# Will this change to a Trainium2 kernel pass its check?

The kernel runs 3 model parts in a row (fnetl, yuan, dsdec) on the 8 cores of one Trainium2 chip. It is written with Tile and Bass and kept as a source tree under src/, which a build step joins into one file. The check builds it, runs it in the instruction-level simulator with the race detector on, and compares the outputs with a reference. The source before the change passes.

## The change

~~~diff
--- a/src/common/constants.py
+++ b/src/common/constants.py
@@ -29,12 +29,10 @@
     at, blocks = VECTORS[name]
     return kit.arena["VEC"][:, at + first : at + first + (blocks if count is None else count)]
 def start_tables(kit, engine):
-    a = kit.arena
+    a, ins, rows = kit.arena, kit.ins, kit.arena["VECR"]
     table = kit.nc.inline_tensor(tables(), name="tables")
-    kit.stream.start(Load("IDF", a["IDF"], a["IDF"][:], table[:, 0:128]), engine)
-    kit.stream.start(Load("TABF", a["TABF"], a["TABF"][:], table[:, 128:640]), engine)
-def start_vectors(kit, engine):
-    ins, rows = kit.ins, kit.arena["VECR"]
+    kit.stream.start(Load("IDF", a["IDF"], a["IDF"][:], table[:, 0:128]))
+    loads = [Load("TABF", a["TABF"], a["TABF"][:], table[:, 128:640])]
     for name, (at, blocks) in VECTORS.items():
         src = ins[name]
         if name in ("dsdec_cos", "dsdec_sin"):
@@ -42,19 +40,20 @@
             dst = rows[at : at + 1, :].rearrange("a (r w) -> a r w", r=4)
         else:
             src, dst = src[:].rearrange("(r w) -> r w", w=128), rows[at : at + blocks, :]
-        kit.stream.start(Load(name, rows, dst, src), engine)
+        loads.append(Load(name, rows, dst, src))
+    kit.stream.aside(engine, loads)
 def cast_tables(kit):
     nc, dve, a, hold = kit.nc, kit.dve, kit.arena, kit.stream.hold
     hold(nc.vector, "IDF")
     identity = dve.tick(nc.vector.tensor_copy(a["CB"][:, :128], a["IDF"][:]))
     nc.vector.memset(a["ONES_B"][:], 1.0)
     nc.vector.memset(a["EPS"][:], 1e-6)
-    hold(nc.vector, "TABF")
-    dve.tick(nc.vector.tensor_copy(a["CB"][:, 128:640], a["TABF"][:]))
     return identity
 def turn_vectors(kit, bank):
     nc, pe, dve, a = kit.nc, kit.pe, kit.dve, kit.arena
-    kit.stream.hold(nc.tensor, *VECTORS)
+    kit.stream.hold(nc.vector, "TABF")
+    nc.vector.tensor_copy(a["CB"][:, 128:640], a["TABF"][:])
+    kit.stream.hold(nc.tensor, "TABF")
     turned = a.bank(bank, ROWS, dtype=mybir.dt.bfloat16)
     pe.hold(nc.vector, pe.tick(nc.tensor.transpose(turned, a["VECR"][:ROWS, :], a["CB"][:ROWS, :ROWS])))
     return dve.tick(nc.vector.tensor_copy(a["VEC"][:, :ROWS], turned))
--- a/src/common/exchange.py
+++ b/src/common/exchange.py
@@ -2,13 +2,15 @@
 class Exchange:
     def __init__(self, tc):
         self.tc = tc
-    def _send(self, src, dst, watched, **form):
-        with self.tc.collective(replica_groups=CORES, shared_outs=[watched], sems=1) as cc:
-            (arrived,) = cc.sems
-            step = cc.remote_dma_broadcast_einops(dst, src, remote_sem=arrived, **form)
-            cc.wait_inc(arrived, step, acquire=[watched])
-    def gather(self, src, dst, pattern="R p f -> S p R f"):
-        self._send(src, dst, dst, repeat=pattern)
-    def scatter(self, src, dst, pattern="R p S f -> S p R f"):
-        self._send(src, dst, dst, rearrange=pattern)
+    def _send(self, parts, **form):
+        with self.tc.collective(replica_groups=CORES, shared_outs=[dst for _, dst in parts], sems=len(parts)) as cc:
+            steps = [
+                cc.remote_dma_broadcast_einops(dst, src, remote_sem=arrived, **form) for (src, dst), arrived in zip(parts, cc.sems)
+            ]
+            for (_, dst), arrived, step in zip(parts, cc.sems, steps):
+                cc.wait_inc(arrived, step, acquire=[dst])
+    def gather(self, *parts, pattern="R p f -> S p R f"):
+        self._send(parts, repeat=pattern)
+    def scatter(self, *parts, pattern="R p S f -> S p R f"):
+        self._send(parts, rearrange=pattern)
 
--- a/src/common/stream.py
+++ b/src/common/stream.py
@@ -12,8 +12,9 @@
         self.turn = 0
         self.section = None
         self.pending, self.tickets = [], {}
+        self.side, self.side_count = tc.alloc_semaphore("stream_side"), 0
     def enter(self, section):
-        self.section, self.counts = section, [0] * RING
+        self.section, self.counts, self.side_count = section, [0] * RING, 0
     def plan(self, *lists):
         for loads in lists:
             self.pending += loads
@@ -26,8 +27,15 @@
             load = self.pending.pop(0)
             size -= kilobytes(load)
             self.start(load)
-    def start(self, load, engine=None):
-        engine = engine or self.nc.sync
+    def aside(self, engine, loads):
+        for load in loads:
+            engine.dma_start(load.dst, load.src).then_inc(self.side, 16)
+        self.side_count += 16 * len(loads)
+        for load in loads:
+            self.section.at(self.side, self.side_count, (load.target,))
+            self.tickets[load.key] = [Ticket(self.section, self.side, self.side_count)]
+    def start(self, load):
+        engine = self.nc.sync
         i = self.turn % RING
         self.turn += 1
         if self.counts[i]:
--- a/src/fnetl/stage_rows.py
+++ b/src/fnetl/stage_rows.py
@@ -7,8 +7,6 @@
     nc, a, pe, act, dve = kit.nc, kit.arena, kit.pe, kit.act, kit.dve
     with kit.section("fnetl_rows") as s:
         constants.start_tables(kit, nc.scalar)
-        kit.stream.feed(until="X4")
-        constants.start_vectors(kit, nc.scalar)
         kit.stream.feed(until="WQ")
         nc.scalar.preload_act_table_set(norm.TABLES)
         identity = constants.cast_tables(kit)
--- a/src/schedule.py
+++ b/src/schedule.py
@@ -25,14 +25,12 @@
     dsdec(kit)
     assert not kit.stream.pending, kit.stream.pending[0].key
 def gather_halves(kit, name):
-    for part in range(2):
-        kit.exchange.gather(flat(kit.arena[f"{name}{part}"]), kit.arena[f"IN{part}"][:])
+    kit.exchange.gather(*((flat(kit.arena[f"{name}{part}"]), kit.arena[f"IN{part}"][:]) for part in range(2)))
 def scatter_parts(kit):
-    for part in range(2):
-        kit.exchange.scatter(kit.arena[f"OUT{part}"][:], kit.arena[f"IN{part}"][:])
+    kit.exchange.scatter(*((kit.arena[f"OUT{part}"][:], kit.arena[f"IN{part}"][:]) for part in range(2)))
 def send_rows(kit, rows, out, count, width):
     whole = kit.nc.dram_tensor(f"rows_{width}", [8 * count, width], mybir.dt.bfloat16)
-    kit.exchange.gather(rows[:count, :], whole[:, :], "R p f -> S (R p) f")
+    kit.exchange.gather((rows[:count, :], whole[:, :]), pattern="R p f -> S (R p) f")
     kit.nc.sync.dma_start(out[:, :], whole[:, :])
 def fnetl(kit):
     nc, a = kit.nc, kit.arena
@@ -46,7 +44,7 @@
     stage_norm.run(kit)
 def yuan(kit):
     a = kit.arena
-    kit.exchange.gather(flat(a["ZN"]), a["GZ"][:])
+    kit.exchange.gather((flat(a["ZN"]), a["GZ"][:]))
     prepare.turn_angles(kit, 0)
     send_rows(kit, a["Y0R"], kit.outs[0], 80, 1024)
     stage_attention.run(kit)
@@ -59,21 +57,21 @@
     stage_finish.run(kit)
 def dsdec(kit):
     nc, a, exchange = kit.nc, kit.arena, kit.exchange
-    exchange.gather(flat(a["Y1X"]), a["GX"][:])
+    exchange.gather((flat(a["Y1X"]), a["GX"][:]))
     m3s_key_rows(kit)
     stage_cache.turn_sequence(kit, 1)
     send_rows(kit, a["Y1R"], kit.outs[1], 40, 2048)
     stage_queries.run(kit)
-    exchange.scatter(a["QS"][:], a["GQ"][:])
+    exchange.scatter((a["QS"][:], a["GQ"][:]))
     stage_cache.turn_sequence(kit, 2)
     with kit.section("dsdec_weights"):
         kit.stream.feed(until="WD3")
     stage_attend.run(kit)
-    exchange.scatter(a["CS"][:], a["GC"][:])
+    exchange.scatter((a["CS"][:], a["GC"][:]))
     stage_out.run(kit)
-    exchange.gather(flat(a["OS"]), a["GO"][:])
+    exchange.gather((flat(a["OS"]), a["GO"][:]))
     dsdec_ffn.run(kit)
-    exchange.gather(flat(a["FS"]), a["GF"][:])
+    exchange.gather((flat(a["FS"]), a["GF"][:]))
     dsdec_finish.run(kit)
     nc.sync.dma_start(kit.outs[2][:, :], a["Y2R"][:24, :])
 def m3s_key_rows(kit):
~~~

## Review

The diff adds a semaphore stream_side and a method aside, and changes start, in src/common/stream.py. This read of that file is to find out how tickets, hold, feed and the ring counts work before the change, and which later wait uses a ticket's count.

~~~text
$ cat -n src/common/stream.py | sed -n '1,75p'
1	from collections import namedtuple
2	RING = 8
3	Load = namedtuple("Load", "key target dst src")
4	Ticket = namedtuple("Ticket", "section sem value")
5	def kilobytes(load):
6	    return load.dst.free_nbytes() / 1024
7	class Stream:
8	    def __init__(self, tc):
9	        self.nc = tc.nc
10	        self.sems = [tc.alloc_semaphore(f"stream_{i}") for i in range(RING)]
11	        self.counts = [0] * RING
12	        self.turn = 0
13	        self.section = None
14	        self.pending, self.tickets = [], {}
15	    def enter(self, section):
16	        self.section, self.counts = section, [0] * RING
17	    def plan(self, *lists):
18	        for loads in lists:
19	            self.pending += loads
20	    def feed(self, size=None, *, until=None, after=None):
21	        if after:
22	            after[0].hold(self.nc.sync, after[1])
23	        if until:
24	            size = sum(map(kilobytes, self.pending[: 1 + max(i for i, x in enumerate(self.pending) if x.key == until)]))
25	        while self.pending and size >= kilobytes(self.pending[0]) - 0.01:
26	            load = self.pending.pop(0)
27	            size -= kilobytes(load)
28	            self.start(load)
29	    def start(self, load, engine=None):
30	        engine = engine or self.nc.sync
31	        i = self.turn % RING
32	        self.turn += 1
33	        if self.counts[i]:
34	            engine.wait_ge(self.sems[i], self.counts[i])
35	        engine.dma_start(load.dst, load.src).then_inc(self.sems[i], 16)
36	        self.counts[i] += 16
37	        self.section.at(self.sems[i], self.counts[i], (load.target,))
38	        self.tickets.setdefault(load.key, []).append(Ticket(self.section, self.sems[i], self.counts[i]))
39	    def hold(self, engine, *keys):
40	        for ticket in (t for key in keys for t in self.tickets[key]):
41	            if ticket.section is self.section:
42	                engine.wait_ge(ticket.sem, ticket.value)
~~~

The printed lines show that hold waits on a ticket's semaphore and value, and waits solely when the ticket's section is the current one. The diff touches src/fnetl/stage_rows.py. This read is to find out where turn_vectors runs in relation to cast_tables, and which instructions there stand between the two or use CB beyond column 128.

~~~text
$ cat -n src/fnetl/stage_rows.py | sed -n '1,60p'
1	from concourse import mybir
2	from src.common import constants, norm
3	from src.common.constants import vec
4	from src.fnetl import dft
5	MULT = mybir.AluOpType.mult
6	def run(kit):
7	    nc, a, pe, act, dve = kit.nc, kit.arena, kit.pe, kit.act, kit.dve
8	    with kit.section("fnetl_rows") as s:
9	        constants.start_tables(kit, nc.scalar)
10	        kit.stream.feed(until="X4")
11	        constants.start_vectors(kit, nc.scalar)
12	        kit.stream.feed(until="WQ")
13	        nc.scalar.preload_act_table_set(norm.TABLES)
14	        identity = constants.cast_tables(kit)
15	        full = dft.own_sums(kit, identity, lambda: constants.turn_vectors(kit, 0))
16	        banks = [a.bank(b, 320) for b in dft.V_BANKS]
17	        dve.chain()
18	        count, rate = norm.centered(kit, full, banks, [a.bank(6, 80), a.bank(7, 80)], vec(kit, "fnetl_g_a0"))
19	        act.hold(nc.vector, count)
20	        dve.chain()
21	        for h in range(2):
22	            out = a[f"X1B{h}"]
23	            dve.tick(nc.vector.tensor_tensor(out[:], a["CV"][:, 4 * h : 4 * h + 4, :], norm.over(rate, 4), MULT))
24	            s.ends(dve, out)
25	        s.ends(pe, *a.get("CB", "CT", "CTT", "X", "XO", "CD", "SD", "PT", "VECR", "VB", "SQ", "ONES_B"))
26	        s.ends(act, *a.get("PT", "VB", "VS", "CV", "SQ", "LNR", "EPS"))
27	        s.ends(dve, *a.get("IDF", "CB", "TABF", "VEC", "ONES_B", "EPS", "CTT", "PT", "VB", "VS", "CV", "LNR"))
28	        s.ends_all(pe, act, dve)
~~~

src/fnetl/stage_rows.py passes turn_vectors as a callback to dft.own_sums at line 15, after cast_tables at line 14; where the callback fires is not shown there. This read of src/fnetl/dft.py, imported at line 4, is to find out what runs before and after the callback, and which instructions read CB columns 128 to 640.

~~~text
$ cat -n src/fnetl/dft.py | sed -n '1,60p'
1	from concourse import mybir
2	from src.fnetl.config import KD, KT, ROWS
3	BANK_OF = {m: (1 + m // 3, 160 * (m % 3)) for m in range(KD)}
4	V_BANKS = (4, 5)
5	def own_sums(kit, identity, meanwhile):
6	    nc, a, pe, act, dve, hold = kit.nc, kit.arena, kit.pe, kit.act, kit.dve, kit.stream.hold
7	    ident, ctt, pt = a["CB"], a["CTT"], a["PT"]
8	    dve.hold(nc.tensor, identity)
9	    hold(nc.tensor, "CT0", "CT1")
10	    turned = a.bank(0, 800, dtype=mybir.dt.bfloat16)
11	    for i in range(KT):
12	        for c in range(2):
13	            at = 80 * (2 * i + c)
14	            ins = nc.tensor.transpose(turned[:, at : at + 80], a["CT"][:80, c, 128 * i : 128 * i + 128], ident[:80, :80])
15	    pe.hold(nc.vector, pe.tick(ins))
16	    ct_ready = dve.tick(nc.vector.tensor_copy(ctt[:].rearrange("p i t -> p (i t)"), turned))
17	    dve.hold(nc.tensor, ct_ready)
18	    full = {}
19	    for i in range(KT):
20	        hold(nc.tensor, f"X{i}")
21	        for m in range(KD):
22	            bank, at = BANK_OF[m]
23	            ins = nc.tensor.matmul(
24	                a.bank(bank, 160, at=at), a["X"][:, i, 128 * m : 128 * m + 128], ctt[:, i, :],
25	                start=i == 0 and m % 3 == 0, stop=i == KT - 1, skip_group_check=True,
26	            )
27	            if i == KT - 1 and (m % 3 == 2 or m == KD - 1):
28	                full[bank] = pe.tick(ins)
29	    ready = {}
30	    for bank, count in full.items():
31	        line, engine = (act, nc.scalar) if bank % 2 else (dve, nc.vector)
32	        first, blocks = 3 * (bank - 1), min(3, KD - 3 * (bank - 1))
33	        both = a.bank(bank, 160 * blocks).rearrange("p (m c t) -> p m c t", m=blocks, c=2)
34	        pe.hold(engine, count)
35	        if line is act:
36	            nc.scalar.copy(pt[:, first : first + blocks, 0, :], both[:, :, 0, :])
37	            ins = nc.scalar.mul(pt[:, first : first + blocks, 1, :], both[:, :, 1, :], -1.0)
38	        else:
39	            nc.vector.tensor_copy(pt[:, first : first + blocks, 0, :], both[:, :, 0, :])
40	            ins = nc.vector.tensor_scalar_mul(pt[:, first : first + blocks, 1, :], both[:, :, 1, :], -1.0)
41	        ready[bank] = (line, line.tick(ins))
42	    meanwhile()
43	    def value(m):
44	        return a.bank(V_BANKS[m // 4], ROWS, at=ROWS * (m % 4))
45	    for m in range(KD):
46	        nc.tensor.matmul(
47	            value(m), a["XO"][:80, 128 * m : 128 * m + 128], ident[:80, :80], start=m % 4 == 0, stop=False, skip_group_check=True
48	        )
49	    for k in range(KD):
50	        if k % 3 == 0:
51	            line, count = ready[BANK_OF[k][0]]
52	            line.hold(nc.tensor, count)
53	        for c, place in enumerate(("CD", "SD")):
54	            hold(nc.tensor, f"{place}{k}")
55	            last = k == KD - 1 and c == 1
56	            for m in range(KD):
57	                ins = nc.tensor.matmul(
58	                    value(m), a[place][:, k, 128 * m : 128 * m + 128], pt[:, k, c, :], start=False, stop=last, skip_group_check=True
59	                )
60	                if last and m % 4 == 3:
~~~

In src/fnetl/dft.py the callback fires at line 42, after each core's CT and X work; lines 1 to 60 read CB as ident with 80 columns at most. Hazards so far: a stream_side count that survives a section, a lost VECR or TABF wait, IN and OUT parts overlapping in the merged collectives. What do enter, at and ends do in src/common/section.py, the likely home of kit.section?

~~~text
$ cat -n src/common/section.py | sed -n '1,60p'
1	class Section:
2	    def __init__(self, kit, name):
3	        self.kit, self.done = kit, {}
4	        self.guard = kit.tc.tile_critical(name=name, done=self.done)
5	    def __enter__(self):
6	        for line in self.kit.lines:
7	            line.n = 0
8	        self.kit.arena.touched.clear()
9	        self.kit.stream.enter(self)
10	        self.guard.__enter__()
11	        return self
12	    def ends(self, line, *tensors):
13	        self.at(line.sem, line.n, tensors)
14	    def ends_all(self, *lines):
15	        for line in lines:
16	            self.ends(line, *(self.kit.arena.banks[i] for i in sorted(self.kit.arena.touched)))
17	    def at(self, sem, value, tensors):
18	        self.done.setdefault((sem, value), []).extend(t[:] for t in tensors)
19	    def __exit__(self, *exc):
20	        for line in self.kit.lines:
21	            if line.n:
22	                self.at(line.sem, line.n, ())
23	        return self.guard.__exit__(*exc)
~~~

Section lines show that enter resets the counts and that done maps each semaphore and value to tensors, handed to tile_critical at line 4; nothing there clears a semaphore. The reset of side_count rests on tile_critical. Where does lib/concourse define tile_critical, its done argument and any clearing of semaphores?

~~~text
$ grep -rnE 'def tile_critical|def collective|def remote_dma_broadcast_einops|def wait_inc|class .*Critical|def sem_clear|def alloc_semaphore' lib/concourse
(library or docs, not printed)
~~~

The same section lines leave open where the arena places memory. The diff merges the gathers into IN0 and IN1 and the scatters from OUT0 and OUT1 to IN0 and IN1. Which lines of src/ place or use IN0, IN1, OUT0, OUT1, VECR, TABF, IDF, and call gather_halves or scatter_parts?

~~~text
$ grep -rnE '"IN[01]"|IN\{|"OUT[01]"|OUT\{|VECR|TABF|IDF|gather_halves|scatter_parts' src
src/schedule.py:27:def gather_halves(kit, name):
src/schedule.py:29:        kit.exchange.gather(flat(kit.arena[f"{name}{part}"]), kit.arena[f"IN{part}"][:])
src/schedule.py:30:def scatter_parts(kit):
src/schedule.py:32:        kit.exchange.scatter(kit.arena[f"OUT{part}"][:], kit.arena[f"IN{part}"][:])
src/schedule.py:42:    gather_halves(kit, "X1B")
src/schedule.py:45:    scatter_parts(kit)
src/schedule.py:53:    scatter_parts(kit)
src/schedule.py:55:    gather_halves(kit, "H2T")
src/schedule.py:57:    scatter_parts(kit)
src/common/evacuate.py:18:            s.ends(kit.act, a[f"OUT{m // per_part}"])
src/common/evacuate.py:19:            s.ends(kit.dve, a[f"OUT{m // per_part}"])
src/common/constants.py:34:    kit.stream.start(Load("IDF", a["IDF"], a["IDF"][:], table[:, 0:128]), engine)
src/common/constants.py:35:    kit.stream.start(Load("TABF", a["TABF"], a["TABF"][:], table[:, 128:640]), engine)
src/common/constants.py:37:    ins, rows = kit.ins, kit.arena["VECR"]
src/common/constants.py:48:    hold(nc.vector, "IDF")
src/common/constants.py:49:    identity = dve.tick(nc.vector.tensor_copy(a["CB"][:, :128], a["IDF"][:]))
src/common/constants.py:52:    hold(nc.vector, "TABF")
src/common/constants.py:53:    dve.tick(nc.vector.tensor_copy(a["CB"][:, 128:640], a["TABF"][:]))
src/common/constants.py:59:    pe.hold(nc.vector, pe.tick(nc.tensor.transpose(turned, a["VECR"][:ROWS, :], a["CB"][:ROWS, :ROWS])))
src/common/plan.py:16:    "IDF": ("K", 1536, (128, 128), f32),
src/common/plan.py:31:    "TABF": ("C", 8768, (128, 512), f32),
src/common/plan.py:32:    "VECR": ("C", 11328, (128, 128), bf),
src/common/plan.py:37:    "OUT0": ("E", 0, (128, 8, 320), bf),
src/common/plan.py:38:    "OUT1": ("E", 5120, (128, 8, 320), bf),
src/common/plan.py:39:    "IN0": ("E", 10240, (128, 8, 320), bf),
src/common/plan.py:40:    "IN1": ("E", 15360, (128, 8, 320), bf),
src/common/fold.py:3:    return kit.arena[f"OUT{part}"][:].rearrange("p s (m t) -> p s m t", m=blocks)
src/common/fold.py:6:    got, out = a[f"IN{part}"], a.bank(bank, cols)
src/common/fold.py:8:        identity = a["CB"][:, :128] if before.dtype == mybir.dt.bfloat16 else a["IDF"][:]
src/fnetl/stage_rows.py:25:        s.ends(pe, *a.get("CB", "CT", "CTT", "X", "XO", "CD", "SD", "PT", "VECR", "VB", "SQ", "ONES_B"))
src/fnetl/stage_rows.py:27:        s.ends(dve, *a.get("IDF", "CB", "TABF", "VEC", "ONES_B", "EPS", "CTT", "PT", "VB", "VS", "CV", "LNR"))
src/fnetl/stage_ffn.py:34:        got = a[f"IN{part}"][:].rearrange("p r (k t) -> p r k t", k=4)
src/fnetl/stage_ffn.py:73:            s.ends(act, a[f"OUT{m // 4}"])
src/fnetl/stage_ffn.py:74:            s.ends(dve, a[f"OUT{m // 4}"])
src/fnetl/stage_ffn.py:88:        s.ends(pe, *a.get("IN0", "IN1", "WU1", "BAB"))
src/fnetl/stage_norm.py:32:        s.ends(pe, *a.get("CB", "IDF", "X1R", "IN0", "IN1", "VB", "SQ", "SQ2", "ONES_B", "Y0T"))
src/yuan/stage_ffn.py:9:        parts = [a[f"IN{part}"][:].rearrange("p r (k t) -> p r k t", k=KD // 2) for part in range(2)]
src/yuan/stage_ffn.py:36:        s.ends(pe, *a.get("IN0", "IN1", "WG", "WU"))
src/yuan/stage_finish.py:22:        s.ends(pe, *a.get("IN0", "IN1", "X2", "Y1T", "CB", "IDF"))
src/yuan/stage_norm.py:33:        s.ends(pe, *a.get("IN0", "IN1", "Y0T", "SQ2", "ONES_B", "CB"))
~~~

The second result places OUT0 and OUT1 at E 0 and 5120 and IN0 and IN1 at E 10240 and 15360; the first put tile_critical in lib/concourse/tile_rust.pyi line 849 and collective in tile.py line 2266. TABF at C 8768 and VECR at C 11328 lie in src/common/plan.py. Which tiles there share bytes with TABF, VECR, IDF or the exchange tiles?

~~~text
$ cat -n src/common/plan.py | sed -n '1,80p'
1	from concourse import mybir
2	bf, f32 = mybir.dt.bfloat16, mybir.dt.float32
3	REGIONS = {
4	    "K": 7168,
5	    "A": 44032,
6	    "B": 32768,
7	    "C": 24576,
8	    "D": 16384,
9	    "F": 27648,
10	    "H": 14336,
11	    "E": 45056,
12	}
13	PLACES = {
14	    "CB": ("K", 0, (128, 640), bf),
15	    "ONES_B": ("K", 1280, (128, 128), bf),
16	    "IDF": ("K", 1536, (128, 128), f32),
17	    "VEC": ("K", 2048, (128, 114), f32),
18	    "EPS": ("K", 2528, (128, 1), f32),
19	    "COS2": ("K", 2560, (128, 320), bf),
20	    "SIN2": ("K", 3200, (128, 320), bf),
21	    "M3": ("K", 3840, (128, 128), bf),
22	    "STAT": ("K", 4096, (128, 64), f32),
23	    "LNR": ("K", 4352, (128, 160), f32),
24	    "X": ("A", 0, (128, 5, 1024), bf),
25	    "CD": ("A", 10240, (128, 8, 1024), bf),
26	    "SD": ("A", 26624, (128, 8, 1024), bf),
27	    "CT": ("C", 0, (128, 2, 640), bf),
28	    "CTT": ("C", 2560, (128, 5, 160), bf),
29	    "PT": ("C", 4160, (128, 8, 2, 80), bf),
30	    "XO": ("C", 6720, (128, 1024), bf),
31	    "TABF": ("C", 8768, (128, 512), f32),
32	    "VECR": ("C", 11328, (128, 128), bf),
33	    "CSN": ("C", 11584, (128, 2, 3, 128), bf),
34	    "Y0R": ("C", 13120, (128, 1024), bf),
35	    "WU1": ("D", 0, (128, 8, 512), bf),
36	    "WD1": ("D", 8192, (128, 4, 1024), bf),
37	    "OUT0": ("E", 0, (128, 8, 320), bf),
38	    "OUT1": ("E", 5120, (128, 8, 320), bf),
39	    "IN0": ("E", 10240, (128, 8, 320), bf),
40	    "IN1": ("E", 15360, (128, 8, 320), bf),
41	    "VS": ("E", 20480, (128, 8, 80), f32),
42	    "VB": ("E", 37120, (128, 8, 80), bf),
43	    "CV": ("E", 23040, (128, 8, 80), f32),
44	    "SQ": ("E", 25600, (128, 8, 80), bf),
45	    "X1B0": ("E", 26880, (128, 4, 80), bf),
46	    "X1B1": ("E", 27520, (128, 4, 80), bf),
47	    "X1R": ("E", 28160, (128, 8, 80), f32),
48	    "H1": ("E", 30720, (128, 4, 640), bf),
49	    "FOLD": ("H", 0, (128, 4, 256), f32),
50	    "BAB": ("E", 21760, (128, 8), bf),
51	    "Y0T": ("E", 35840, (128, 8, 80), bf),
52	    "WG": ("A", 0, (128, 16, 688), bf),
53	    "WU": ("A", 22016, (128, 16, 688), bf),
54	    "WQ": ("B", 0, (128, 16, 256), bf),
55	    "WK": ("B", 8192, (128, 16, 256), bf),
56	    "WV": ("B", 16384, (128, 16, 256), bf),
57	    "WO": ("B", 24576, (128, 2, 2048), bf),
58	    "WDN": ("C", 0, (128, 6, 2048), bf),
59	    "GZ": ("E", 10240, (128, 8, 320), bf),
60	    "GZC": ("E", 15360, (128, 8, 320), bf),
61	    "ZN": ("E", 20480, (128, 8, 40), bf),
62	    "AB": ("E", 21120, (128, 2, 2, 320), bf),
63	    "H2T0": ("E", 21120, (128, 8, 40), bf),
64	    "H2T1": ("E", 21760, (128, 8, 40), bf),
65	    "QK": ("E", 23680, (128, 4, 320), bf),
66	    "Y1T": ("E", 23680, (128, 16, 40), bf),
67	    "V": ("E", 26240, (128, 3, 256), bf),
68	    "P": ("E", 27776, (128, 2, 3, 320), bf),
69	    "HID": ("E", 27776, (128, 6, 320), bf),
70	    "Y1R": ("E", 27776, (128, 2048), bf),
71	    "PTT": ("E", 31616, (128, 2, 3, 320), bf),
72	    "SG": ("E", 31872, (128, 2, 320), f32),
73	    "MIX": ("E", 37120, (128, 2, 320), bf),
74	    "X2": ("E", 38400, (128, 16, 40), f32),
75	    "HT": ("E", 40960, (128, 16, 40), f32),
76	    "SQ2": ("E", 43520, (128, 16, 40), bf),
77	    "WG3": ("A", 0, (128, 16, 684), bf),
78	    "WU3": ("A", 21888, (128, 16, 684), bf),
79	    "LATT": ("B", 0, (128, 4, 3, 1024), bf),
80	    "ROTT": ("B", 24576, (128, 3, 1024), bf),
~~~

The plan lines place TABF in C 8768 to 10816, VECR in 11328 to 11584, XO in 6720 to 8768, IN0 and IN1 in E 10240 to 20480, with OUT0 and OUT1 below 10240, so these stand apart. Which lines of src/ read CB past column 128, call the changed functions start, start_vectors, gather or scatter, or use VECTORS?

~~~text
$ grep -rnE '"CB"|stream\.start|start_vectors|start_tables|cast_tables|turn_vectors|\.gather\(|\.scatter\(|VECTORS|alloc_semaphore|^    "[a-z0-9_]+": \(' src
src/schedule.py:29:        kit.exchange.gather(flat(kit.arena[f"{name}{part}"]), kit.arena[f"IN{part}"][:])
src/schedule.py:32:        kit.exchange.scatter(kit.arena[f"OUT{part}"][:], kit.arena[f"IN{part}"][:])
src/schedule.py:35:    kit.exchange.gather(rows[:count, :], whole[:, :], "R p f -> S (R p) f")
src/schedule.py:49:    kit.exchange.gather(flat(a["ZN"]), a["GZ"][:])
src/schedule.py:62:    exchange.gather(flat(a["Y1X"]), a["GX"][:])
src/schedule.py:67:    exchange.scatter(a["QS"][:], a["GQ"][:])
src/schedule.py:72:    exchange.scatter(a["CS"][:], a["GC"][:])
src/schedule.py:74:    exchange.gather(flat(a["OS"]), a["GO"][:])
src/schedule.py:76:    exchange.gather(flat(a["FS"]), a["GF"][:])
src/common/lines.py:4:        self.sem = tc.alloc_semaphore(f"line_{name}")
src/common/stream.py:10:        self.sems = [tc.alloc_semaphore(f"stream_{i}") for i in range(RING)]
src/common/constants.py:7:VECTORS = {}
src/common/constants.py:14:    VECTORS[_name] = (_at, _blocks)
src/common/constants.py:29:    at, blocks = VECTORS[name]
src/common/constants.py:31:def start_tables(kit, engine):
src/common/constants.py:34:    kit.stream.start(Load("IDF", a["IDF"], a["IDF"][:], table[:, 0:128]), engine)
src/common/constants.py:35:    kit.stream.start(Load("TABF", a["TABF"], a["TABF"][:], table[:, 128:640]), engine)
src/common/constants.py:36:def start_vectors(kit, engine):
src/common/constants.py:38:    for name, (at, blocks) in VECTORS.items():
src/common/constants.py:45:        kit.stream.start(Load(name, rows, dst, src), engine)
src/common/constants.py:46:def cast_tables(kit):
src/common/constants.py:49:    identity = dve.tick(nc.vector.tensor_copy(a["CB"][:, :128], a["IDF"][:]))
src/common/constants.py:53:    dve.tick(nc.vector.tensor_copy(a["CB"][:, 128:640], a["TABF"][:]))
src/common/constants.py:55:def turn_vectors(kit, bank):
src/common/constants.py:57:    kit.stream.hold(nc.tensor, *VECTORS)
src/common/constants.py:59:    pe.hold(nc.vector, pe.tick(nc.tensor.transpose(turned, a["VECR"][:ROWS, :], a["CB"][:ROWS, :ROWS])))
src/common/plan.py:14:    "CB": ("K", 0, (128, 640), bf),
src/common/fold.py:8:        identity = a["CB"][:, :128] if before.dtype == mybir.dt.bfloat16 else a["IDF"][:]
src/common/fold.py:11:        ins = nc.tensor.matmul(out, a["CB"][:, :128], got[:, r, :], start=before is None and r == 0, stop=r == 7)
src/fnetl/config.py:8:    "fnetl_cos_t": (ALL, None),
src/fnetl/config.py:9:    "fnetl_sin_t": (ALL, None),
src/fnetl/config.py:10:    "fnetl_w_m0up": (None, ALL),
src/fnetl/config.py:11:    "fnetl_b_m0up": (ALL,),
src/fnetl/config.py:12:    "fnetl_w_m0down": (ALL, None),
src/fnetl/stage_rows.py:9:        constants.start_tables(kit, nc.scalar)
src/fnetl/stage_rows.py:11:        constants.start_vectors(kit, nc.scalar)
src/fnetl/stage_rows.py:14:        identity = constants.cast_tables(kit)
src/fnetl/stage_rows.py:15:        full = dft.own_sums(kit, identity, lambda: constants.turn_vectors(kit, 0))
src/fnetl/stage_rows.py:25:        s.ends(pe, *a.get("CB", "CT", "CTT", "X", "XO", "CD", "SD", "PT", "VECR", "VB", "SQ", "ONES_B"))
src/fnetl/stage_rows.py:27:        s.ends(dve, *a.get("IDF", "CB", "TABF", "VEC", "ONES_B", "EPS", "CTT", "PT", "VB", "VS", "CV", "LNR"))
(85 lines in all)
~~~

The plan lines also show tiles that share bytes with these: WDN (C 0 to 24576) covers TABF and VECR, and GZ and GZC lie on IN0 and IN1. Among the open hazards are the semaphore slots and waits of a collective with two sems, which an earlier grep placed at lib/concourse/tile.py line 2266. What does collective require of shared_outs and sems?

~~~text
$ cat -n lib/concourse/tile.py | sed -n '2266,2345p'
(library or docs, not printed)
~~~

The src grep was cut at 40 of 85 lines, so it did not show the complete list of CB readers; fold.py lines 8 and 11 read the first 128 columns. The tile.py lines showed that a collective draws its sems in turn from a ring of slots. How many vectors does VECTORS in src/common/constants.py hold, and what is ROWS?

~~~text
$ cat -n src/common/constants.py | sed -n '1,61p'
1	import numpy as np
2	from concourse import mybir
3	from src.common.stream import Load
4	COPY = mybir.ActivationFunctionType.Copy
5	IDENT, TURN_Y, TURN_D, CAUSAL, BLOCKS = 0, 128, 256, 384, 512
6	MASKED = -float(2**100)
7	VECTORS = {}
8	_COLUMNS = (
9	    ("fnetl_g_a0", 8), ("fnetl_b_a0", 8), ("fnetl_b_m0up", 4), ("fnetl_b_m0down", 8), ("fnetl_g_b0", 8), ("fnetl_b_b0", 8),
10	    ("yuan_g_a", 16), ("yuan_g_m", 16), ("dsdec_g_a", 16), ("dsdec_g_c", 4), ("dsdec_g_m", 16), ("dsdec_cos", 1), ("dsdec_sin", 1),
11	)
12	_at = 0
13	for _name, _blocks in _COLUMNS:
14	    VECTORS[_name] = (_at, _blocks)
15	    _at += _blocks
16	ROWS = _at
17	def tables():
18	    t = np.zeros((128, 640), np.float32)
19	    t[:, :128] = np.eye(128)
20	    for e in range(128):
21	        t[(e + 64) % 128, TURN_Y + e] = -1.0 if e < 64 else 1.0
22	        half, lane = e // 64 * 64, e % 64
23	        t[half + (lane + 32) % 64, TURN_D + e] = -1.0 if lane < 32 else 1.0
24	    t[:, CAUSAL : CAUSAL + 128] = np.triu(np.full((128, 128), MASKED), 1)
25	    for b in range(3):
26	        t[32 * b : 32 * b + 32, BLOCKS + b] = 1.0
27	    return t
28	def vec(kit, name, first=0, count=None):
29	    at, blocks = VECTORS[name]
30	    return kit.arena["VEC"][:, at + first : at + first + (blocks if count is None else count)]
31	def start_tables(kit, engine):
32	    a = kit.arena
33	    table = kit.nc.inline_tensor(tables(), name="tables")
34	    kit.stream.start(Load("IDF", a["IDF"], a["IDF"][:], table[:, 0:128]), engine)
35	    kit.stream.start(Load("TABF", a["TABF"], a["TABF"][:], table[:, 128:640]), engine)
36	def start_vectors(kit, engine):
37	    ins, rows = kit.ins, kit.arena["VECR"]
38	    for name, (at, blocks) in VECTORS.items():
39	        src = ins[name]
40	        if name in ("dsdec_cos", "dsdec_sin"):
41	            src = src[:, :].unsqueeze(1).to_broadcast([1, 4, 32])
42	            dst = rows[at : at + 1, :].rearrange("a (r w) -> a r w", r=4)
43	        else:
44	            src, dst = src[:].rearrange("(r w) -> r w", w=128), rows[at : at + blocks, :]
45	        kit.stream.start(Load(name, rows, dst, src), engine)
46	def cast_tables(kit):
47	    nc, dve, a, hold = kit.nc, kit.dve, kit.arena, kit.stream.hold
48	    hold(nc.vector, "IDF")
49	    identity = dve.tick(nc.vector.tensor_copy(a["CB"][:, :128], a["IDF"][:]))
50	    nc.vector.memset(a["ONES_B"][:], 1.0)
51	    nc.vector.memset(a["EPS"][:], 1e-6)
52	    hold(nc.vector, "TABF")
53	    dve.tick(nc.vector.tensor_copy(a["CB"][:, 128:640], a["TABF"][:]))
54	    return identity
55	def turn_vectors(kit, bank):
56	    nc, pe, dve, a = kit.nc, kit.pe, kit.dve, kit.arena
57	    kit.stream.hold(nc.tensor, *VECTORS)
58	    turned = a.bank(bank, ROWS, dtype=mybir.dt.bfloat16)
59	    pe.hold(nc.vector, pe.tick(nc.tensor.transpose(turned, a["VECR"][:ROWS, :], a["CB"][:ROWS, :ROWS])))
60	    return dve.tick(nc.vector.tensor_copy(a["VEC"][:, :ROWS], turned))
~~~

VECTORS holds 13 keys, and ROWS is their sum, 114 of 128 rows; with TABF aside starts 14 loads, so every ticket asks 14 times 16, or 224, the full total. The merged collectives stay open. An earlier grep put wait_inc at tile.py line 727. Does one wait cover its own destination, and how does it treat a second broadcast in flight?

~~~text
$ cat -n lib/concourse/tile.py | sed -n '727,806p'
(library or docs, not printed)
~~~

The wait_inc lines say that a core's later reads and writes of an acquired buffer wait for the announced arrivals, and that a wait belongs behind the core's own transfers of the set it announces; the changed _send keeps to that. An earlier grep put remote_dma_broadcast_einops at tile.py line 952. Do two sends in one collective there need separate slots, ordering, or protection of their sources?

~~~text
$ cat -n lib/concourse/tile.py | sed -n '952,1031p'
(library or docs, not printed)
~~~

The last lines answered in part: each send takes a remote_sem, its destination tensor has to be among the declared shared_outs, and it carries the issue-order token; the entry wait goes on the first operation of the collective in every basic block. They do not spell out source protection for the gather and scatter sends. Left open: slot-ring reuse with two sems, clearing of stream_side, CB readers in norm, and E tiles past plan line 80. Does the changed kernel pass the check?

## Verdict

1. The change puts TABF and the 13 vectors on one semaphore, stream_side, started from nc.scalar; IDF moves to nc.sync; the CB 128:640 cast moves into turn_vectors; two-part exchanges share one collective.
2. Before, ring counts and per-key holds guarded the loads (stream.py 29-42). Now every ticket carries the total, 14 x 16 = 224, so completion order cannot matter. The vector engine waits before reading TABF, the tensor engine before transposing VECR.
3. The late cast: dft.py 12-47 reads at most 80 columns of CB, and the transpose 114, all behind identity. The later VEC tick and s.ends(dve, CB, TABF) at stage_rows.py 27 cover the cast for later sections. A reader of columns past 128 inside norm was not read; likely none.
4. Memory: TABF (C 8768-10816), VECR (C 11328-11584) and XO (C 6720-8768) are disjoint; so are OUT0, OUT1, IN0 and IN1 (plan.py 30-40).
5. The weightiest risk is the merged sends. In the changed _send each has its own slot, its destination is declared, and both waits follow both sends; that meets the order tile.py 727-806 asks for, a wait behind the core's own transfers of its set, and the declared destination that 952-1009 checks. Slot-ring reuse and source protection were not fully read; likely handled by Tile.
6. The reset of stream_side by tile_critical was not read, but the diff shows one call to aside, in start_tables, which stage_rows.py line 9 calls, so no later count depends on it. Outcome: passes.

Forecast: passes.

## The check

~~~text
tile_stack_fnetl_yuan_dsdec.py: 39 modules, 1522 lines
Relative error of output 0 in the simulator: 2.731e-03
Relative error of output 1 in the simulator: 6.062e-03
Relative error of output 2 in the simulator: 6.710e-03
1 passed
~~~

## What the pass rests on

The check passed with relative errors near 0.003 to 0.007, which does not show why. The wait of nc.tensor on stream_side in turn_vectors is the candidate, as the transpose of VECR has no other printed wait on those loads. Which lines of the docs name the race detector?

~~~text
$ grep -rnE '[Rr]ace detector|RaceCondition|race_detect' docs
(library or docs, not printed)
~~~

Which lines in src/common now hold waits on TABF or use the side semaphore?

~~~text
$ grep -rnE '"TABF"|self\.side|transpose\(turned' src/common
src/common/stream.py:15:        self.side, self.side_count = tc.alloc_semaphore("stream_side"), 0
src/common/stream.py:17:        self.section, self.counts, self.side_count = section, [0] * RING, 0
src/common/stream.py:32:            engine.dma_start(load.dst, load.src).then_inc(self.side, 16)
src/common/stream.py:33:        self.side_count += 16 * len(loads)
src/common/stream.py:35:            self.section.at(self.side, self.side_count, (load.target,))
src/common/stream.py:36:            self.tickets[load.key] = [Ticket(self.section, self.side, self.side_count)]
src/common/constants.py:35:    loads = [Load("TABF", a["TABF"], a["TABF"][:], table[:, 128:640])]
src/common/constants.py:54:    kit.stream.hold(nc.vector, "TABF")
src/common/constants.py:55:    nc.vector.tensor_copy(a["CB"][:, 128:640], a["TABF"][:])
src/common/constants.py:56:    kit.stream.hold(nc.tensor, "TABF")
src/common/constants.py:58:    pe.hold(nc.vector, pe.tick(nc.tensor.transpose(turned, a["VECR"][:ROWS, :], a["CB"][:ROWS, :ROWS])))
src/common/plan.py:31:    "TABF": ("C", 8768, (128, 512), f32),
~~~

In the changed source, constants.py line 56 is the wait of nc.tensor, and line 54 holds the vector engine alone. Without line 56, does the check report the transpose at line 58 against the VECR loads?

The hold of nc.tensor on stream_side at constants.py line 56 orders the transpose of VECR at line 58 after all 14 loads that aside starts on nc.scalar. The vector engine's own hold at line 54 does not carry over: the tensor engine's last printed wait on the vector engine before the transpose is ct_ready in dft.py line 17, ahead of line 54, and the holds on X loads count ring semaphores. Without line 56 nothing printed orders the 13 VECR writes before that read, so the race detector should report it.

~~~diff
--- a/src/common/constants.py
+++ b/src/common/constants.py
@@ -53,7 +53,6 @@
     nc, pe, dve, a = kit.nc, kit.pe, kit.dve, kit.arena
     kit.stream.hold(nc.vector, "TABF")
     nc.vector.tensor_copy(a["CB"][:, 128:640], a["TABF"][:])
-    kit.stream.hold(nc.tensor, "TABF")
     turned = a.bank(bank, ROWS, dtype=mybir.dt.bfloat16)
     pe.hold(nc.vector, pe.tick(nc.tensor.transpose(turned, a["VECR"][:ROWS, :], a["CB"][:ROWS, :ROWS])))
     return dve.tick(nc.vector.tensor_copy(a["VEC"][:, :ROWS], turned))
~~~

Should fail with a data race (RaceCondition) on VECR, between a vector load's DMA write and the tensor engine's transpose in turn_vectors; the loads likely land in time, so no uninitialized read comes first.

~~~text
tile_stack_fnetl_yuan_dsdec.py: 39 modules, 1521 lines
E   concourse.bass_interp.WorkerRaceCondition: Worker process crashed during simulation: 1 (exit code 1), 2 (exit code 1), 3 (exit code 1), 4 (exit code 1), 5 (exit code 1), 6 (exit code 1), 7 (exit code 1), 8 (exit code 1)
E   Worker 1 raised bass_rust.RaceCondition: Single-core race (core 0)
E   READ(timed_kernel/VECR_124) without proper synchronization with prior op WRITE(timed_kernel/VECR_124) that updates stream_side to 32, but this READ only waited on stream_side >= 0. The prior op is SDMA packets on HWDGE queue of Activation (qActDynamicHW) engines 0,1,2,3,4,5,6,7 (#3 on engine 0).
E   Prior Instruction I-129 : ACT DMACopy out=[dt.bfloat16@timed_kernel/VECR_124_set:[[128, 8], [1, 128]]] in=[dt.bfloat16@fnetl_g_a0_set:[[128, 8], [1, 128]]] queue=qActDynamicHW mode=Copy oob_is_err=True cce_op=AluOpType.bypass single_packet=False ant_dge_precooked=True  update:S[stream_side]+=16 layer=timed_kernel
E   Current Instruction I-279 :  PE Matmult out=[dt.bfloat16@bank0_set:[[1024, 128], [1, 114]]] in=[dt.bfloat16@timed_kernel/CB_199_set:[[640, 114], [1, 114]], dt.bfloat16@timed_kernel/VECR_124_set:[[128, 114], [1, 128]]] start_tensor_calc=True stop_tensor_calc=True is_transpose=True tile_size=(128, 128) tile_position=(0, 0)  update:S[line_pe]++1 layer=timed_kernel
E   Prior WRITE AP: PhysicalAccessPattern(ap=[[128, 8], [1, 128]], offset=0, dtype=dt.bfloat16, dynamic_ap_info=None, memref='timed_kernel/VECR_124', memsetref='timed_kernel/VECR_124_set', shape_register=None, bass_ap=None)
E   Current READ AP: PhysicalAccessPattern(ap=[[128, 114], [1, 128]], offset=0, dtype=dt.bfloat16, dynamic_ap_info=None, memref='timed_kernel/VECR_124', memsetref='timed_kernel/VECR_124_set', shape_register=None, bass_ap=None)
E   Shadow view of prior WRITE:28
E   Shadow view of current READ:111
E   Prior Instruction Traceback:
E     File "test_sim_stack_fnetl_yuan_dsdec.py", line 1161, in test_tile_stack_fnetl_yuan_dsdec
E       _rtest()
E     File "test_sim_stack_fnetl_yuan_dsdec.py", line 867, in test_tile_stack_fnetl_yuan_dsdec
E       _ret = tile_stack_fnetl_yuan_dsdec_kernel(tc, ins, outs)
E     File "src/main.py:5, in tile_stack_fnetl_yuan_dsdec_kernel
E       schedule__run(tc, ins, outs)
E     File "src/schedule.py:23, in schedule__run
E       schedule__fnetl(kit)
E     File "src/schedule.py:39, in schedule__fnetl
E       fnetl_stage_rows__run(kit)
E     File "src/fnetl/stage_rows.py:9, in fnetl_stage_rows__run
E       common_constants__start_tables(kit, nc.scalar)
E     File "src/common/constants.py:44, in common_constants__start_tables
E       kit.stream.aside(engine, loads)
E     File "src/common/stream.py:32, in aside
E       engine.dma_start(load.dst, load.src).then_inc(self.side, 16)
E   Current Instruction Traceback:
E     File "test_sim_stack_fnetl_yuan_dsdec.py", line 1161, in test_tile_stack_fnetl_yuan_dsdec
E       _rtest()
E     File "test_sim_stack_fnetl_yuan_dsdec.py", line 867, in test_tile_stack_fnetl_yuan_dsdec
E       _ret = tile_stack_fnetl_yuan_dsdec_kernel(tc, ins, outs)
E     File "src/main.py:5, in tile_stack_fnetl_yuan_dsdec_kernel
E       schedule__run(tc, ins, outs)
E     File "src/schedule.py:23, in schedule__run
E       schedule__fnetl(kit)
E     File "src/schedule.py:39, in schedule__fnetl
E       fnetl_stage_rows__run(kit)
E     File "src/fnetl/stage_rows.py:13, in fnetl_stage_rows__run
E       full = fnetl_dft__own_sums(kit, identity, lambda: common_constants__turn_vectors(kit, 0))
E     File "src/fnetl/dft.py:42, in fnetl_dft__own_sums
...
E     File "src/common/constants.py:57, in common_constants__turn_vectors
E       pe.hold(nc.vector, pe.tick(nc.tensor.transpose(turned, a["VECR"][:common_constants__ROWS, :], a["CB"][:common_constants__ROWS, :common_constants__ROWS])))
E   caused by RuntimeError: in instruction I-279: OpDebugInfo(OpDebugInfoData { op_name: None, tensorizer_id: None, filename: Some("tile_stack_fnetl_yuan_dsdec.py"), lineno: Some(427), bass_funcname: Some("common_constants__turn_vectors"), kernel_name: Some("test_tile_stack_fnetl_yuan_dsdec:timed_kernel"), 
E   (The other workers' errors are in this exception's `raised`, and on stderr.)
1 failed
~~~

## Why

In src/common/stream.py, aside starts TABF and the 13 vector loads on one semaphore, stream_side, and gives each of their tickets the full count, 14 times 16, or 224. In turn_vectors (src/common/constants.py) the tensor engine waits for that count before its transpose reads VECR. With that hold alone removed, the run raised RaceCondition: the transpose had waited on stream_side >= 0, while a VECR write raised it to 32. The vector engine's own hold on TABF remained and did not order that read. The runs do not isolate the late CB cast or the merged exchanges; they show just that the whole change passed.

In both passing versions the tensor engine itself waited for the counts of the VECR loads before the transpose, and the run without that wait failed.

Read before the verdict: src/common/stream.py:1-75, src/fnetl/stage_rows.py:1-60, src/fnetl/dft.py:1-60, src/common/section.py:1-60, src/common/plan.py:1-80, lib/concourse/tile.py:2266-2345, src/common/constants.py:1-61, lib/concourse/tile.py:727-806, lib/concourse/tile.py:952-1031.
